# Will this change to a Trainium2 kernel pass its check?

The kernel runs 3 model parts in a row (loftr, citri, dsdec) on the 8 cores of one Trainium2 chip. It is written with Tile and Bass and kept as a source tree under src/, which a build step joins into one file. The check builds it, runs it in the instruction-level simulator with the race detector on, and compares the outputs with a reference. The source before the change passes.

## The change

~~~diff
--- a/src/citri/pair.py
+++ b/src/citri/pair.py
@@ -3,12 +3,12 @@
 HALF = 16
 def norm(k):
     with solo(k, "pair", k.a.h3[:], k.a.h3p[:]):
-        exchange.to_partner(k, ((k.mark.h3, 1),), k.a.h3p[:], k.a.h3[:], k.pair.h3, k.pair.credit)
+        exchange.to_partner(k, ((k.mark.h3, 1),), k.a.h3p[:], k.a.h3[:], k.pair.h3, k.pair.credit, dbg=k.dbg[0])
         k.nc.gpsimd.nop().then_inc(k.mark.pair, 1)
     k.tc.no_sync_barrier()
 def parts(k, n):
     with solo(k, "parts", k.a.psend[:], k.a.precv[:]):
-        exchange.to_partner(k, ((k.pair.credit, HALF), (k.act, n.act)), k.a.precv[:], k.a.psend[:], k.pair.parts)
+        exchange.to_partner(k, ((k.pair.credit, HALF), (k.act, n.act)), k.a.precv[:], k.a.psend[:], k.pair.parts, dbg=k.dbg[1])
         k.nc.gpsimd.nop().then_inc(k.mark.parts, 1)
     k.tc.no_sync_barrier()
 
--- a/src/common/exchange.py
+++ b/src/common/exchange.py
@@ -1,4 +1,4 @@
-from src.common.cores import CHIP_ARMS, engines, target
+from src.common.cores import BY_CORE, CHIP_ARMS, engines, target
 EVERY = [list(range(8))]
 def broadcast(tc, *moves, before=None):
     with tc.collective(replica_groups=EVERY, shared_outs=[dst for dst, _, _ in moves], sems=len(moves)) as cc:
@@ -9,7 +9,7 @@
             cc.wait_inc(recv, inc, acquire=[dst])
         return cc.last_trigger
 GATHER = dict(repeat="R p f -> S p R f")
-def to_partner(k, ready, dst, src, there, credit=None):
+def to_partner(k, ready, dst, src, there, credit=None, dbg=None):
     pool = k.nc.gpsimd
     for arm in pool.switch_core_id(n=CHIP_ARMS):
         other = target(arm, arm.logical % 8 ^ 1)
@@ -19,4 +19,9 @@
         pool.remote_dma(dst, src, remote_sem=there, local_sem=k.sent.pair, **other)
         if credit:
             pool.remote_sem_update(remote_sem=credit, local_sem=k.sent.pair, **other)
+        rank = arm.logical % 8
+        if rank:
+            pool.remote_sem_update(remote_sem=dbg[rank], local_sem=k.dbgs, **target(arm, 0))
+            for i in range(1, 8):
+                pool.nop().then_inc(dbg[i], engines(BY_CORE[i]))
 
--- a/src/common/kernel.py
+++ b/src/common/kernel.py
@@ -21,6 +21,8 @@
         self.small, self.fin, self.mark = sems("small", SMALL), sems("fin", SECTIONS), sems("mark", MARKS)
         self.far, self.sent, self.own = sems("far", ROWS, fresh=True), sems("sent", ROWS + " pair"), sems("own", "y0 y1")
         self.pair = sems("pair", "credit h3 parts", fresh=True)
+        self.dbg = [[tc.alloc_semaphore(f"dbg{j}_{i}", fresh=True) for i in range(8)] for j in range(2)]
+        self.dbgs = tc.alloc_semaphore("dbgs")
         self.y0 = tc.nc.dram_tensor("y0_every", [1280, 512], BF)
         self.y1 = tc.nc.dram_tensor("y1_every", [1024, 1024], BF)
 
--- a/src/schedule.py
+++ b/src/schedule.py
@@ -4,6 +4,7 @@
 from src.citri import out as out2
 from src.citri import plan as plan2
 from src.common import consts, rows, stream
+from src.common.cores import BY_CORE, engines
 from src.common.kernel import START
 from src.common.sections import close, section, solo
 from src.dsdec import cache, context, final, latent, scores, vectors, weights
@@ -82,6 +83,9 @@
     with section(k, "pair", "0123", plan2.PAIR, ("gate", 3, "e2s hid2 wup wgate", "4567")):
         stream.behind(k, 2)
         load3.latent(k)
+        for i in range(1, 8):
+            k.nc.sync.wait_ge(k.dbg[0][i], engines(BY_CORE[i]))
+            k.nc.sync.nop()
         n = vectors.pad(k, n, k.a.wgate)
         n = cache.keys(k, n, 4)
         n = cache.latents(k, n, 5, ((6, 7, 0),))
@@ -100,6 +104,9 @@
     with section(k, "gate", "01234567", plan3.GATE, ("kvs", 1, "kvs"), ("qs", 2, "qs"), ("y1r", 1, "y1r")):
         stream.behind(k, 3)
         stream.run(k, plan3.WUV, load3.third(k))
+        for i in range(1, 8):
+            k.nc.sync.wait_ge(k.dbg[1][i], engines(BY_CORE[i]))
+            k.nc.sync.nop()
         n = down.own(k, n, range(6))
         n = gate.excite(k, n)
         n = w = down.own(k, n, range(6, 8))
~~~

## Review

The change adds debug semaphores: remote increments from each nonzero rank to core 0, self increments on the other ranks, and sync waits in sections pair and gate. What do the helpers in src/common/exchange.py, where the increments are added, do as a whole?

~~~text
$ cat -n src/common/exchange.py | sed -n '1,40p'
1	from src.common.cores import CHIP_ARMS, engines, target
2	EVERY = [list(range(8))]
3	def broadcast(tc, *moves, before=None):
4	    with tc.collective(replica_groups=EVERY, shared_outs=[dst for dst, _, _ in moves], sems=len(moves)) as cc:
5	        if before:
6	            before()
7	        incs = [cc.remote_dma_broadcast_einops(dst, src, remote_sem=recv, **pattern) for (dst, src, pattern), recv in zip(moves, cc.sems)]
8	        for (dst, _, _), recv, inc in zip(moves, cc.sems, incs):
9	            cc.wait_inc(recv, inc, acquire=[dst])
10	        return cc.last_trigger
11	GATHER = dict(repeat="R p f -> S p R f")
12	def to_partner(k, ready, dst, src, there, credit=None):
13	    pool = k.nc.gpsimd
14	    for arm in pool.switch_core_id(n=CHIP_ARMS):
15	        other = target(arm, arm.logical % 8 ^ 1)
16	        assert engines(arm, arm.logical % 8 ^ 1) == 16
17	        for sem, value in ready:
18	            pool.wait_ge(sem, value)
19	        pool.remote_dma(dst, src, remote_sem=there, local_sem=k.sent.pair, **other)
20	        if credit:
21	            pool.remote_sem_update(remote_sem=credit, local_sem=k.sent.pair, **other)
~~~

The change uses BY_CORE, engines, target and CHIP_ARMS from src/common/cores.py. What values do these names hold, and what does engines(BY_CORE[i]) stand for?

~~~text
$ cat -n src/common/cores.py | sed -n '1,60p'
1	from concourse.libnrt import ArmIdentity
2	from concourse.replica_groups import get_dma_mask_from_physical
3	CHIP_ARMS = 128
4	ARMS = [ArmIdentity(k, n=CHIP_ARMS) for k in range(CHIP_ARMS)]
5	BY_CORE = {arm.logical: arm for arm in ARMS}
6	def target(arm, rank):
7	    pa = BY_CORE[arm.logical - arm.logical % 8 + rank].pa
8	    return dict(pid=pa.pnc, routing_id=pa.rid, dma_engine_mask=get_dma_mask_from_physical(arm.pa.phys, pa.phys))
9	def engines(arm, rank=0):
10	    return bin(target(arm, rank)["dma_engine_mask"]).count("1")
11	def arrivals(count):
12	    (total,) = {sum(engines(BY_CORE[c + r]) for r in range(1, 8)) for c in range(0, CHIP_ARMS, 8)}
13	    return total * count
~~~

The change puts waits on the sync engine into the sections pair and gate of src/schedule.py. What stands before these waits in program order?

~~~text
$ cat -n src/schedule.py | sed -n '1,80p'
1	from src.citri import conv, down, gate, pair, up
2	from src.citri import load as load2
3	from src.citri import norm as norm2
4	from src.citri import out as out2
5	from src.citri import plan as plan2
6	from src.common import consts, rows, stream
7	from src.common.kernel import START
8	from src.common.sections import close, section, solo
9	from src.dsdec import cache, context, final, latent, scores, vectors, weights
10	from src.dsdec import down as down3
11	from src.dsdec import load as load3
12	from src.dsdec import mlp as mlp3
13	from src.dsdec import oproj as oproj3
14	from src.dsdec import plan as plan3
15	from src.dsdec import query as query3
16	from src.loftr import kv, load, mlp, norm, oproj, out, query, state
17	from src.loftr import plan as plan1
18	def first(k):
19	    with section(k, "state", "01234567", plan1.STATE, ("state", 4, "ssend")):
20	        load.start(k)
21	        n = consts.fixed(k, START)
22	        k.nc.tensor.wait_ge(k.dve, 1)
23	        consts.warm(k, 3, 60)
24	        n, ready = norm.run(k, n)
25	        n = p = kv.project(k, n, ready)
26	        consts.warm(k, 5, 12)
27	        n = kv.counts(k, n)
28	        n = kv.activate(k, n, p.pe)
29	        n = kv.state(k, n, k.mark.state)
30	        n = query.project(k, n)
31	        n = cache.latents(k, n, 0, ((2, 3, 0), (6, 7, 0)))
32	        n = load2.taps(k, n)
33	        n = load2.columns(k, n)
34	        n = load.columns(k, n)
35	        n = consts.means(k, n)
36	        n = state.blank(k, n)
37	        close(k, n, "state")
38	    return n
39	def between(k, b, bank):
40	    before = []
41	    def wait(n):
42	        before.append(n.pe)
43	        return cache.turned(k, n, b, (bank,))
44	    return wait, lambda n: cache.copied(k, n, b, (bank,), before[0], alone=True)
45	def second(k, n):
46	    a = k.a
47	    with section(k, "dense", "0123", plan1.DENSE + plan2.DENSE, ("h3", 1, "h3 wuk", "4567"), ("y0r", 3, "y0r")):
48	        stream.behind(k, 1)
49	        n = vectors.columns(k, n)
50	        n = mlp.bias(k, n)
51	        n = norm2.bias(k, n)
52	        n = conv.diagonals(k, n, range(8))
53	        n = down.begin(k, n)
54	        stream.run(k, plan3.LAT[2], [load3.cache(k, 2)])
55	        stream.run(k, plan1.WO, load.weights(k, "w_o"))
56	        stream.run(k, plan3.LAT[3], [*(load3.cache(k, b) for b in range(3, 6)), load3.keys(k)])
57	        n = cache.latents(k, n, 2, ((1, 6, 0),))
58	        consts.warm(k, 5, 16)
59	        n = state.total(k, n)
60	        n = query.mix(k, n)
61	        n = o = oproj.run(k, n)
62	        n = mlp.norm(k, n, *between(k, 3, (3, 4, 0, 0)))
63	        n = mlp.up(k, n)
64	        n = vectors.turn(k, n)
65	        n = mlp.down(k, n)
66	        stream.run(k, plan1.WMUP, load.weights(k, "w_mup", "w_mdown"))
67	        stream.run(k, plan2.WUP, load2.second(k, o.pe))
68	        down.bias(k)
69	        n, ready = conv.edges(k, n)
70	        n = conv.run(k, n, ready, lambda n: out.copy(k, out.turn(k, n), n.pe + 1, k.mark.y0r))
71	        c = n.pe
72	        n = vectors.blank(k, n)
73	        n = norm2.run(k, n, c, *between(k, 4, (4, 5, 0, 0)))
74	        k.nc.vector.wait_ge(k.dve, n.dve)
75	        k.nc.vector.nop().then_inc(k.mark.h3, 1)
76	        n = u = up.run(k, n, True)
77	        stream.run(k, plan3.WQ, load3.second(k, c))
78	        close(k, n, "dense")
79	    k.tc.no_sync_barrier()
80	    return n, [u.act - 3 + b for b in range(4)]
~~~

Section dense marks k.mark.h3 from the vector engine at line 75 of src/schedule.py. Where are pair.norm and pair.parts called, and what follows pair.parts?

~~~text
$ cat -n src/schedule.py | sed -n '157,215p'
157	    pair.norm(k)
158	    stream.release(k)
159	    n = half(k, n, free)
160	    gate.gather(k)
161	    stream.release(k)
162	    pair.parts(k, n)
163	    got = []
164	    query3.scatter(k, lambda: got.append(third(k, n)))
165	    (n,) = got
166	    stream.release(k)
167	    with solo(k, "rows1", k.y1[:, :], a.y1r[:]):
168	        rows.send(k, out2.places(k, k.y1), k.far.y1, k.sent.y1)
169	        k.nc.gpsimd.nop().then_inc(k.mark.rows1, 1)
170	    k.tc.no_sync_barrier()
171	    with solo(k, "y0", k.y0[:, :], a.y0r[:]):
172	        rows.keep(k, out.places(k, k.y0), k.own.y0)
173	        rows.landed(k, k.y0, k.far.y0, 3, (k.own.y0, 48), k.mark.y0)
174	    rows.store(k, k.y0[:, :], k.outs[0][:, :])
175	    n = fourth(k, n)
176	    with solo(k, "y1", k.y1[:, :], a.y1r[:]):
177	        rows.keep(k, out2.places(k, k.y1), k.own.y1)
178	        rows.landed(k, k.y1, k.far.y1, 2, (k.own.y1, 32), k.mark.y1)
179	    sent = oproj3.gather_mix(k)
180	    rows.store(k, k.y1[0:512, :], k.outs[1][0:512, :], sent)
181	    with section(k, "project", "34", plan3.PROJECT, ("os", 1, "os")):
182	        n = oproj3.oproj(k, n, k.mark.os)
183	        consts.warm(k, 3, 32)
184	        close(k, n, "project")
185	    oproj3.gather_o(k)
186	    stream.release(k)
187	    with section(k, "mlp", "2356", plan3.MLP, ("hid3", 1, "hid3")):
188	        stream.behind(k, 5)
189	        stream.run(k, plan3.WDOWN, load3.sixth(k))
190	        n = mlp3.norm(k, n)
191	        n = mlp3.gate(k, n, k.mark.hid3)
192	        consts.warm(k, 6, 24)
193	        close(k, n, "mlp")
194	    sent = mlp3.gather_hidden(k)
195	    rows.store(k, k.y1[512:1024, :], k.outs[1][512:1024, :], sent)
196	    with section(k, "final", "01234", plan3.FINAL, *((f"out{q}", 1, f"y2r{q}") for q in range(4))):
197	        n = d = down3.down(k, n)
198	        final.send(k, d)
199	        k.nc.gpsimd.wait_ge(k.sent.pair, 48)
200	        consts.warm(k, 1, 30)
201	        n = final.total(k, n)
202	        close(k, n, "final")
203	    for q in range(4):
204	        (k.nc.sync if q % 2 else k.nc.scalar).dma_start(out=k.outs[2][:, q * 512:q * 512 + 512], in_=k.a.y2r[q][:])
~~~

What do the sender and the receiver in src/common/rows.py wait for on gpsimd and on sync?

~~~text
$ cat -n src/common/rows.py | sed -n '1,40p'
1	from concourse import mybir
2	from src.common.cores import CHIP_ARMS, arrivals, engines, target
3	def keep(k, places, own):
4	    for dst, src in places[0]:
5	        k.nc.sync.dma_start(out=dst, in_=src).then_inc(own, 16)
6	def send(k, places, far, sent, ready=(), ends=()):
7	    pool = k.nc.gpsimd
8	    for arm in pool.switch_core_id(n=CHIP_ARMS):
9	        rank = arm.logical % 8
10	        if rank:
11	            for sem, value in ready:
12	                pool.wait_ge(sem, value)
13	            for dst, src in places[rank]:
14	                pool.remote_dma(dst, src, remote_sem=far, local_sem=sent, **target(arm, 0))
15	            pool.nop().then_inc(far, arrivals(len(places[rank])))
16	            for sem, count in ends:
17	                pool.wait_ge(sem, engines(arm) * count)
18	def landed(k, every, far, count, own, mark):
19	    sp = k.nc.sync
20	    sp.clobber_nop([sp.lower_ap(every[:, :])])
21	    for sem, value in ((far, arrivals(count)), own):
22	        sp.wait_ge(sem, value)
23	    sp.nop().then_inc(mark, 1)
24	def store(k, every, out, send=None):
25	    store = k.nc.sync.dma_start(out=out, in_=every, cond=k.nc.sync.partition_id() == 0, max_dma_last_dim=512)
26	    if send:
27	        order = mybir.DependencyInfo(mybir.DependencyClass.Sync, mybir.DependencyReason.DATA)
28	        k.tc.add_manual_dep(store.ins, send.ins.name, order, reason="behind the send")
29	    k.tc.no_sync_barrier()
~~~

The pair exchange on gpsimd uses the pair, sent and mark semaphores. Which lines of src/ wait for or increment k.pair, k.sent, k.far and the marks?

~~~text
$ grep -rnE 'k\.pair|k\.sent|k\.far|mark\.(h3|parts|pair)|alloc_semaphore' src
src/citri/down.py:62:    nc.vector.wait_ge(k.pair.parts, HALF)
src/citri/up.py:11:        nc.tensor.wait_ge(k.pair.h3, HALF)
src/citri/pair.py:6:        exchange.to_partner(k, ((k.mark.h3, 1),), k.a.h3p[:], k.a.h3[:], k.pair.h3, k.pair.credit)
src/citri/pair.py:7:        k.nc.gpsimd.nop().then_inc(k.mark.pair, 1)
src/citri/pair.py:11:        exchange.to_partner(k, ((k.pair.credit, HALF), (k.act, n.act)), k.a.precv[:], k.a.psend[:], k.pair.parts)
src/citri/pair.py:12:        k.nc.gpsimd.nop().then_inc(k.mark.parts, 1)
src/schedule.py:75:        k.nc.vector.nop().then_inc(k.mark.h3, 1)
src/schedule.py:154:        rows.send(k, out.places(k, k.y0), k.far.y0, k.sent.y0)
src/schedule.py:168:        rows.send(k, out2.places(k, k.y1), k.far.y1, k.sent.y1)
src/schedule.py:173:        rows.landed(k, k.y0, k.far.y0, 3, (k.own.y0, 48), k.mark.y0)
src/schedule.py:178:        rows.landed(k, k.y1, k.far.y1, 2, (k.own.y1, 32), k.mark.y1)
src/schedule.py:199:        k.nc.gpsimd.wait_ge(k.sent.pair, 48)
src/common/exchange.py:19:        pool.remote_dma(dst, src, remote_sem=there, local_sem=k.sent.pair, **other)
src/common/exchange.py:21:            pool.remote_sem_update(remote_sem=credit, local_sem=k.sent.pair, **other)
src/common/kernel.py:15:            return SimpleNamespace(**{n: tc.alloc_semaphore(f"{kind}_{n}", **options) for n in names.split()})
src/common/kernel.py:18:        self.pe, self.act, self.dve, self.pool = (tc.alloc_semaphore(f"at_{n}") for n in Counts._fields)
src/common/kernel.py:19:        self.ring = [tc.alloc_semaphore(f"ring{i}") for i in range(RING)]
src/common/kernel.py:20:        self.go = tc.alloc_semaphore("go")
src/dsdec/final.py:9:    rows.send(k, places, k.far.fs, k.sent.fs, ((k.dve, n.dve),), ((k.sent.y0, 3), (k.sent.y1, 2), (k.sent.fs, 1)))
src/dsdec/final.py:15:    nc.vector.wait_ge(k.far.fs, arrivals(1))
~~~

The change adds 2 times 8 plus 1 semaphores, all those of dbg with the fresh option. Which lines in lib/concourse define alloc_semaphore and fresh?

~~~text
$ grep -rnE 'alloc_semaphore|\bfresh\b|fresh_sem|num_semaphores|NUM_SEM|MAX_SEM' lib/concourse
(library or docs, not printed)
~~~

The grep pointed to lib/concourse/tile_rust.pyi lines 734 to 749 for the fresh option, and schedule line 199 waits for k.sent.pair while nothing waits for dbgs. What are the conditions for fresh ids, and what is asked of semaphores at the kernel's end?

~~~text
$ cat -n lib/concourse/tile_rust.pyi | sed -n '715,775p'
(library or docs, not printed)
~~~

The change passes dbgs to remote_sem_update as local_sem. Which lines of the interpreter in lib/concourse/bass_interp.py handle semaphore races, semaphores at the end and remote increments?

~~~text
$ grep -rnE '[Ss]emaphore race|sem_race|remote_sem|local_sem|nonzero at|outstanding|sem_clear|sem.*unordered|RaceDetect' lib/concourse/bass_interp.py
(library or docs, not printed)
~~~

The interpreter's grep pointed to lib/concourse/bass_interp.py lines 5484 to 5491, where a check at program end stands beside check_outstanding_dma. What does the end of a core's program require of outstanding DMAs and semaphores?

~~~text
$ cat -n lib/concourse/bass_interp.py | sed -n '5472,5535p'
(library or docs, not printed)
~~~

With a race detector and check_outstanding_dma set, the end-of-program check at lines 5479 to 5492 rejects a DMA's increment if no engine of the same core awaited it, which likely touches dbgs. The passing kernel drains its sent counts in the final section at lines 9 of src/dsdec/final.py and 199 of src/schedule.py. What do the surrounding lines of final.py show about the order of these drains and the last sends?

~~~text
$ cat -n src/dsdec/final.py | sed -n '1,30p'
1	from src.common.ops import OP
2	from src.common import rows, transposes
3	from src.common.cores import arrivals
4	def blank(k, n):
5	    k.nc.gpsimd.memset(k.a.fall[:], 0.0).then_inc(k.pool, 1)
6	    return n._replace(pool=n.pool + 1)
7	def send(k, n):
8	    places = [[(k.a.fall[:, r, :], k.a.fs[:])] for r in range(8)]
9	    rows.send(k, places, k.far.fs, k.sent.fs, ((k.dve, n.dve),), ((k.sent.y0, 3), (k.sent.y1, 2), (k.sent.fs, 1)))
10	def total(k, n):
11	    nc, a = k.nc, k.a
12	    o = a.fall[:].rearrange("p r (i t) -> p (r i) t", i=2)
13	    nc.vector.wait_ge(k.dve, n.dve)
14	    nc.vector.tensor_tensor(a.y2T[:, 0:2, :], a.fs[:].rearrange("p (i t) -> p i t", i=2), a.xn[:, 0:2, :], OP.add).then_inc(k.dve, 1)
15	    nc.vector.wait_ge(k.far.fs, arrivals(1))
16	    for q in range(4):
17	        at, end = max(4 * q, 2), 4 * q + 4
18	        nc.vector.tensor_tensor(a.y2T[:, at:end, :], o[:, at:end, :], a.xn[:, at:end, :], OP.add).then_inc(k.dve, 1)
19	    for q in range(4):
20	        nc.tensor.wait_ge(k.dve, n.dve + q + 2)
21	        transposes.turn(k, q, ((a.y2T[:, 4 * q + b, :], b * 128) for b in range(4))).then_inc(k.pe, 1)
22	        engine, copy = ((nc.scalar, nc.scalar.copy), (nc.vector, nc.vector.tensor_copy))[q % 2]
23	        engine.wait_ge(k.pe, n.pe + q + 1)
24	        copy(a.y2r[q][:], a.bf(q)[0:48, 0:512]).then_inc(getattr(k.mark, f"out{q}"), 1)
25	    return n._replace(pe=n.pe + 4, dve=n.dve + 5)
~~~

Of the sent counts, final.py line 9 awaits y0, y1 and fs, and line 199 of src/schedule.py awaits sent.pair, so dbgs stays undrained. The undrained dbgs weighs most. Which outcome does the check print for the changed kernel?

## Verdict

1. The change adds updates from ranks 1 to 7 to rank 0 in both pair exchanges, self increments on those ranks, and sync waits in sections pair and gate.
2. Deadlock: pair.norm (line 157 of src/schedule.py) is traced before half (159), and pair.parts (162) after half and before third (164). The first awaits mark.h3 from section dense, the second the credit and k.act. Neither awaits a later sync instruction in the lines read, so a cycle is unlikely.
3. Counts: each dbg id of index 1 to 7 has one remote producer on rank 0 and gpsimd elsewhere, which adds engines(BY_CORE[i]). The remote gain is likely the mask's bit count, as the asserted 16 and HALF suggest.
4. Local side: each update also names k.dbgs as its local_sem. The passing kernel drains sent.pair at line 199 and sent.y0, sent.y1 and sent.fs in final.py line 9. The change adds no wait on k.dbgs. Tile clears it when the context closes, unless it is freed earlier, and with a race detector and check_outstanding_dma set, bass_interp.py lines 5480 to 5492 raise for a DMA's increment if no engine of the same core awaited it. That risk weighs most: an increment not ordered with the clear, a semaphore race.

Forecast: semaphore race.

## The check

~~~text
tile_stack_loftr_citri_dsdec.py: 49 modules, 1649 lines
E   concourse.bass_interp.WorkerRaceCondition: Worker process crashed during simulation: 2 (exit code 1), 3 (exit code 1), 4 (exit code 1), 5 (exit code 1), 6 (exit code 1), 7 (exit code 1), 8 (exit code 1)
E   Worker 2 raised bass_rust.SemaphoreRace: Pool (I-8261) clears semaphore 183:dbgs from 32 to 0 but is not ordered after these increments of it, which may then land after it:
E     Pool (I-2049) (incremented it to 16)
E     Pool (I-3810) (incremented it to 32)
E   (The other workers' errors are in this exception's `raised`, and on stderr.)
1 failed
~~~

## Finding the cause

The check crashed workers 2 to 8 and printed a semaphore race for worker 2: Pool clears dbgs from 32 to 0 without an order after the increments to 16 and 32. Line 9 of src/dsdec/final.py holds the drains of sent.y0, sent.y1 and sent.fs. Does a drain of dbgs in that list, on gpsimd of ranks 1 to 7, let the check pass?

The message on worker 2 names semaphore 183, dbgs: Pool clears it from 32 to 0 without an order after the increments to 16 and 32. The change's remote_sem_update in src/common/exchange.py passes local_sem=k.dbgs on ranks 1 to 7, once in pair.norm and once in pair.parts, so the count reaches 2 times 16 on worker 2. The change adds sync waits for dbg, but no wait for dbgs. The passing kernel drains the other local counts: sent.pair at line 199 of src/schedule.py, sent.y0, sent.y1 and sent.fs through ends at line 9 of src/dsdec/final.py. The clear at the close thus has nothing to order it after the two increments of dbgs.

~~~diff
--- a/src/dsdec/final.py
+++ b/src/dsdec/final.py
@@ -6,7 +6,7 @@
     return n._replace(pool=n.pool + 1)
 def send(k, n):
     places = [[(k.a.fall[:, r, :], k.a.fs[:])] for r in range(8)]
-    rows.send(k, places, k.far.fs, k.sent.fs, ((k.dve, n.dve),), ((k.sent.y0, 3), (k.sent.y1, 2), (k.sent.fs, 1)))
+    rows.send(k, places, k.far.fs, k.sent.fs, ((k.dve, n.dve),), ((k.sent.y0, 3), (k.sent.y1, 2), (k.sent.fs, 1), (k.dbgs, 2)))
 def total(k, n):
     nc, a = k.nc, k.a
     o = a.fall[:].rearrange("p r (i t) -> p (r i) t", i=2)
~~~

The check likely passes. Lines 10 and 16 to 17 of src/common/rows.py make gpsimd of ranks 1 to 7 wait for engines(arm) times 2 on dbgs, the printed 32 on worker 2, ahead of the clear; rank 0 makes no such increment and takes no wait.

~~~text
tile_stack_loftr_citri_dsdec.py: 49 modules, 1649 lines
Relative error of output 0 in the simulator: 2.717e-03
Relative error of output 1 in the simulator: 4.004e-03
Relative error of output 2 in the simulator: 4.575e-03
1 passed
~~~

## Why

In src/common/exchange.py the change's remote_sem_update names local_sem=k.dbgs on ranks 1 to 7, once in pair.norm and once in pair.parts, and the change adds no wait on dbgs; its sync waits are on k.dbg. The first run raised SemaphoreRace on worker 2: Pool clears dbgs from 32 to 0, not ordered after the increments to 16 and 32. The sole edit after it added (k.dbgs, 2) to the ends in src/dsdec/final.py, which gpsimd awaits in rows.send on ranks 1 to 7, and the check then passed.

In these runs the kernel failed while the local count dbgs had no wait, and passed once gpsimd of ranks 1 to 7 awaited it in section final, where the source before the change already awaits its sent counts.

Read before the verdict: src/common/exchange.py:1-40, src/common/cores.py:1-60, src/schedule.py:1-80, src/schedule.py:157-215, src/common/rows.py:1-40, lib/concourse/tile_rust.pyi:715-775, lib/concourse/bass_interp.py:5472-5535, src/dsdec/final.py:1-30.
